# Will this change to a Trainium2 kernel pass its check?

The kernel runs 3 model parts in a row (tinyllama, hgrn, minicpm2) on the 8 cores of one Trainium2 chip. It is written with Tile and Bass and kept as a source tree under src/, which a build step joins into one file. The check builds it, runs it in the instruction-level simulator with the race detector on, and compares the outputs with a reference. The source before the change passes.

## The change

~~~diff
--- a/src/common/arena.py
+++ b/src/common/arena.py
@@ -4,6 +4,7 @@
 from src.common.epochs import INDEX
 ALIGN = 64
 LIMIT = 207 * 1024
+SMALL = 1024
 @dataclass(frozen=True)
 class Buf:
     name: str
@@ -21,18 +22,33 @@
         return INDEX[self.born] <= INDEX[other.dies] and INDEX[other.born] <= INDEX[self.dies]
 def each(name, shape, dtype, born, dies):
     return [Buf(f"{name}{c}", shape, dtype, born, dies) for c in range(COUNT)]
-def pack(bufs):
-    at, placed = {}, []
-    for b in sorted(bufs, key=lambda b: (INDEX[b.born] - INDEX[b.dies], -b.bytes)):
-        taken = sorted((at[p.name], at[p.name] + p.bytes) for p in placed if p.meets(b))
+def fit(order):
+    at, top, placed = {}, 0, []
+    for b in order:
         spot = 0
-        for lo, hi in taken:
+        for lo, hi in sorted((at[p.name], at[p.name] + p.bytes) for p in placed if p.meets(b)):
             if spot + b.bytes <= lo:
                 break
             spot = max(spot, hi)
         at[b.name] = spot
+        top = max(top, spot + b.bytes)
         placed.append(b)
-    top = max(at[b.name] + b.bytes for b in bufs)
+    return at, top
+def pack(bufs, rounds=600):
+    order = sorted(bufs, key=lambda b: (b.bytes < SMALL, INDEX[b.born] - INDEX[b.dies], -b.bytes))
+    large = sum(b.bytes >= SMALL for b in bufs)
+    at, top = fit(order)
+    seed = 1
+    for _ in range(rounds):
+        if top <= LIMIT:
+            break
+        seed = (seed * 1103515245 + 12345) % 2**31
+        i, j = seed // 7 % large, seed // 7919 % large
+        trial = list(order)
+        trial.insert(j, trial.pop(i))
+        found = fit(trial)
+        if found[1] <= top:
+            order, (at, top) = trial, found
     assert top <= LIMIT, f"the plan needs {top} bytes a partition"
     return at
 class Arena:
--- a/src/common/boxes.py
+++ b/src/common/boxes.py
@@ -1,23 +1,21 @@
 from src.common.arena import Buf
-from src.common.chunks import COUNT, HALF, HALVES, WIDTH
+from src.common.chunks import COUNT, HALF, WIDTH
 from src.common.types import BF16, CORES, F32, P
 HID_TILES = 8
 PLAN = [
     *[Buf(f"box{c}{i}", (P, CORES * 2 * WIDTH), BF16, "start", "end") for c in range(COUNT) for i in range(2)],
     *[Buf(f"row_box{c}{i}", (CORES, WIDTH), F32, "start", "end") for c in range(COUNT) for i in range(2)],
-    *[Buf(f"y_box{i}", (HALF, CORES, 2 * P), BF16, "start", "end") for i in range(HALVES)],
     Buf("hid_box", (P, CORES * HID_TILES * WIDTH), BF16, "start", "end"),
 ]
 class Boxes:
     def __init__(self, arena):
         self.wide = [[arena.take(f"box{c}{i}") for i in range(2)] for c in range(COUNT)]
         self.rows = [[arena.take(f"row_box{c}{i}") for i in range(2)] for c in range(COUNT)]
-        self.y = [arena.take(f"y_box{i}") for i in range(HALVES)]
         self.hid = arena.take("hid_box")
         self.turn, self.row_turn = [0] * COUNT, [0] * COUNT
     def all(self):
         pairs = [box for kind in (self.wide, self.rows) for pair in kind for box in pair]
-        return [box[:] for box in (*pairs, *self.y, self.hid)]
+        return [box[:] for box in (*pairs, self.hid)]
     def next(self, c, width=WIDTH, parts=2):
         box = self.wide[c][self.turn[c] % 2]
         self.turn[c] += 1
@@ -26,6 +24,12 @@
         box = self.rows[c][self.row_turn[c] % 2]
         self.row_turn[c] += 1
         return box[:]
+    def outputs(self):
+        n = CORES * 2 * P
+        flat = [self.hid[0:HALF, i * n : (i + 1) * n] for i in range(CORES * HID_TILES * WIDTH // n)]
+        spare, busy = self.wide[0][(self.turn[0] + 1) % 2], self.wide[1][(self.turn[1] + 1) % 2]
+        flat += [spare[0:HALF, 0:n], busy[0:HALF, n // 2 : n + n // 2]]
+        return [x.rearrange("p (r f) -> p r f", r=CORES) for x in flat]
     def hidden(self, first, tiles):
         lo, n = first * CORES * WIDTH, tiles * CORES * WIDTH
         return self.hid[:, lo : lo + n].rearrange("p (r i t) -> p r i t", r=CORES, i=tiles)
--- a/src/common/outputs.py
+++ b/src/common/outputs.py
@@ -1,16 +1,22 @@
+from src.common.arena import each
 from src.common.chunks import HALF, HALVES, WIDTH
 from src.common.types import BF16, P
-def send(kit, c, y, tok, out):
-    nc = kit.nc
-    ps = kit.bank("tr", [HALF, HALVES, 2, P], dtype=BF16)
-    for i in range(HALVES):
-        for j in range(2):
-            nc.tensor.transpose(ps[:, i, j, :], y[:, j, i * HALF : (i + 1) * HALF], kit.consts.ident[:])
-    nc.scalar.copy(tok[:], ps[:].rearrange("p i j f -> p i (j f)"))
-    owners = out.shape[-1] // (2 * P)
-    for i, got in enumerate(kit.boxes.y):
-        kit.line.gather(got[:], tok[:, i, :], "R p f -> S p R f")
+PLAN = [b for layer in range(2) for b in each(f"y_tok{layer}_", (HALF, HALVES, 2 * P), BF16, "h_close", "m_close")]
+class Outputs:
+    def __init__(self, kit):
+        self.kit, self.places = kit, kit.boxes.outputs()
+    def turn(self, layer, c, y):
+        nc = self.kit.nc
+        tok = self.kit.take(f"y_tok{layer}_{c}")
+        ps = self.kit.bank("tr", [HALF, HALVES, 2, P], dtype=BF16)
+        for i in range(HALVES):
+            for j in range(2):
+                nc.tensor.transpose(ps[:, i, j, :], y[:, j, i * HALF : (i + 1) * HALF], self.kit.consts.ident[:])
+        nc.scalar.copy(tok[:], ps[:].rearrange("p i j f -> p i (j f)"))
+        return tok
+    def store(self, c, i, tok, out):
+        got, owners = self.places.pop(0), out.shape[-1] // (2 * P)
+        self.kit.line.gather(got, tok[:, i, :], "R p f -> S p R f")
         lo = c * WIDTH + i * HALF
-        store = nc.sync.dma_start(out=out[lo : lo + HALF, :].rearrange("p (r f) -> p r f", r=owners), in_=got[:, 0:owners, :])
-    return store
+        self.kit.nc.sync.dma_start(out=out[lo : lo + HALF, :].rearrange("p (r f) -> p r f", r=owners), in_=got[:, 0:owners, :])
 
--- a/src/hgrn/close.py
+++ /dev/null
@@ -1,4 +0,0 @@
-from src.common import outputs
-def store(kit, c):
-    return outputs.send(kit, c, kit.kept["h_y"][c], kit.take(f"h_y_tok{c}"), kit.outs[1])
-
--- a/src/hgrn/enter.py
+++ b/src/hgrn/enter.py
@@ -1,17 +1,21 @@
 from src.common import norms
 from src.common.exchange import ROWS
 from src.common.types import ACT
-def run(kit, c):
+def prepare(kit, c):
     nc = kit.nc
     y = kit.kept["t_y"][c]
-    gy, sq, ss = (kit.take(f"h_{name}{c}") for name in ("gy", "sq0", "ss0"))
+    gy, sq = kit.take(f"h_gy{c}"), kit.take(f"h_sq0{c}")
     nc.scalar.activation(sq[:], y[:], ACT.Square)
     for j in range(2):
         nc.vector.tensor_scalar_mul(gy[:, j, :], y[:, j, :], kit.vectors.col("h_g_a", j))
+    kit.kept["h_ready"] = (gy, sq)
+def send(kit, c):
+    (gy, sq), ss = kit.kept.pop("h_ready"), kit.take(f"h_ss0{c}")
     norms.square_sums(kit, [sq[:, j, :] for j in range(2)], ss[:])
     gy_all, ss_all = kit.boxes.next(c), kit.boxes.next_row(c)
+    kit.line.gather(gy_all, gy[:])
+    landed = kit.line.last
     kit.line.gather(ss_all, ss[:], ROWS)
-    kit.line.gather(gy_all, gy[:])
     kit.kept.setdefault("h_in", []).append((gy_all, ss_all))
-    return kit.line.last
+    return landed
 
--- a/src/hgrn/oproj.py
+++ b/src/hgrn/oproj.py
@@ -13,7 +13,7 @@
     got = kit.boxes.next(c)[0:CT]
     kit.line.gather(got, kit.kept["h_mixT"][c][:])
     kit.kept.setdefault("h_mix_all", []).append(got)
-def run(kit, c, after=None):
+def run(kit, c):
     nc = kit.nc
     w, mix, y = kit.kept["h_w_o"], kit.kept["h_mix_all"][c], kit.kept["t_y"][c]
     t = mix.shape[-1]
@@ -25,10 +25,10 @@
         nc.vector.scalar_tensor_tensor(x1[:, j, :], ps[:, j, :], kit.vectors.col("h_b_o", j), y[:, j, :], ALU.add, ALU.add)
         nc.vector.tensor_scalar_mul(gx[:, j, :], x1[:, j, :], kit.vectors.col("h_g_m", j))
     nc.scalar.activation(sq[:], x1[:], ACT.Square)
+    gx_all, ss_all = kit.boxes.next(c), kit.boxes.next_row(c)
+    kit.line.gather(gx_all, gx[:])
     norms.square_sums(kit, [sq[:, j, :] for j in range(2)], ss[:])
-    gx_all, ss_all = kit.boxes.next(c), kit.boxes.next_row(c)
     kit.line.gather(ss_all, ss[:], ROWS)
-    kit.line.gather(gx_all, gx[:], after=after)
     kit.kept.setdefault("h_x1", []).append(x1)
     kit.kept.setdefault("h_feed", []).append((gx_all, ss_all))
 
--- a/src/hgrn/plan.py
+++ b/src/hgrn/plan.py
@@ -9,24 +9,23 @@
     Buf("h_w_o", (CT, 2 * CORES, OWN), BF16, "t_attend", "h_mix"),
     *weights.bufs("h_w_gate", KT, HID, 1, "t_attend", "h_ffn"),
     *weights.bufs("h_w_up", KT, HID, 1, "t_attend", "h_ffn"),
-    *weights.bufs("h_w_down", CORES * len(HID_TILES), OWN, 1, "h_project", "h_ffn"),
+    *weights.bufs("h_w_down", CORES * len(HID_TILES), OWN, 1, "h_project", "h_close"),
     Buf("h_half_bias", (CT, 2), F32, "start", "h_mix"),
-    *each("h_gy", (P, 2, WIDTH), BF16, "t_ffn1", "h_project"),
-    *each("h_sq0", (P, 2, WIDTH), BF16, "t_ffn1", "h_project"),
-    *each("h_ss0", (1, WIDTH), F32, "t_ffn1", "h_project"),
+    *each("h_gy", (P, 2, WIDTH), BF16, "t_ffn1", "h_mix"),
+    *each("h_sq0", (P, 2, WIDTH), BF16, "t_ffn1", "h_mix"),
+    *each("h_ss0", (1, WIDTH), F32, "t_ffn1", "h_mix"),
     *each("h_rstd0_col", (HALF, HALVES), F32, "h_project", "h_mix"),
     *each("h_rstd0", (P, WIDTH), F32, "h_project", "h_mix"),
     *[Buf(f"h_{name}{m}", (CT, 3 if name == "pre" else 1, WIDTH), F32, "h_project", "h_mix") for m in range(2) for name in SCRATCH],
     *[b for m in range(2) for b in each(f"h_trail{m}_", (CT, 1, WIDTH), F32, "h_project", "h_mix")],
     *each("h_mixT", (CT, 2, WIDTH), BF16, "h_project", "h_mix"),
     *each("h_x1", (P, 2, WIDTH), F32, "h_mix", "h_close"),
-    *each("h_sq", (P, 2, WIDTH), BF16, "h_mix", "h_mix"),
+    *each("h_sq", (P, 2, WIDTH), BF16, "h_mix", "h_ffn"),
     *each("h_gx", (P, 2, WIDTH), BF16, "h_mix", "h_ffn"),
     *each("h_ss", (1, WIDTH), F32, "h_mix", "h_ffn"),
     *each("h_rstd_col", (HALF, HALVES), F32, "h_ffn", "h_ffn"),
     *each("h_rstd", (P, WIDTH), F32, "h_ffn", "h_ffn"),
-    *each("h_hid", (P, len(HID_TILES), WIDTH), BF16, "h_ffn", "h_ffn"),
-    *each("h_y", (P, 2, WIDTH), BF16, "h_ffn", "m_ffn"),
-    *each("h_y_tok", (HALF, HALVES, OWN), BF16, "m_attend", "m_ffn"),
+    *each("h_hid", (P, len(HID_TILES), WIDTH), BF16, "h_ffn", "h_close"),
+    *each("h_y", (P, 2, WIDTH), BF16, "h_ffn", "m_close"),
 ]
 
--- a/src/hgrn/project.py
+++ b/src/hgrn/project.py
@@ -16,17 +16,20 @@
     rstd, mixT = kit.take(f"h_rstd0{c}"), kit.take(f"h_mixT{c}")
     factors = norms.Factors(kit, ss_all[0:OWNERS, :], kit.take(f"h_rstd0_col{c}"), rstd, D)
     kit.kept.setdefault("h_mixT", []).append(mixT)
-    return [lambda m=m: tile(kit, c, m, gy_all, factors, mixT) for m in range(2)]
-def tile(kit, c, m, gy_all, factors, mixT):
+    banks = {}
+    out = []
+    for m in range(2):
+        out += [lambda m=m, i=i: group(kit, m, i, gy_all, factors, banks) for i in (2, 1, 0)]
+        out.append(lambda m=m: scan(kit, c, m, [banks.pop((m, i)) for i in range(3)], rstd, mixT))
+    return out
+def group(kit, m, i, gy_all, factors, banks):
     w = kit.kept["h_w_yuf"]
-    ps = [kit.bank("acc", [CT, mixT.shape[-1]]) for _ in range(3)]
-    if m == 0:
+    if m == 0 and i == 2:
         factors.sums()
-    for i in (2, 1, 0):
-        accumulate(kit.nc, ps[i][:], [(w.at(k, i * CH + m * CT, CT), gy_all[:, k // 2, k % 2, :]) for k in range(KT)])
-        if m == 0 and i == 2:
-            factors.spread()
-    scan(kit, c, m, ps, factors.out, mixT)
+    ps = banks[m, i] = kit.bank("acc", [CT, factors.out.shape[-1]])
+    accumulate(kit.nc, ps[:], [(w.at(k, i * CH + m * CT, CT), gy_all[:, k // 2, k % 2, :]) for k in range(KT)])
+    if m == 0 and i == 2:
+        factors.spread()
 def scan(kit, c, m, ps, rstd, mixT):
     nc = kit.nc
     pre, side, keep, lose, feed = (kit.arena.again(f"h_{name}{m}") for name in ("pre", "side", "keep", "lose", "feed"))
--- a/src/minicpm2/attention.py
+++ b/src/minicpm2/attention.py
@@ -1,7 +1,7 @@
 from src.common import softmax
 from src.common.types import BF16, P
 from src.minicpm2.config import E, G, HEADS, PAIRS, PAST, POS_TILES
-def run(kit):
+def scores(kit):
     nc = kit.nc
     qb, kT = kit.kept.pop("m_qb"), kit.kept.pop("m_kT")
     s = kit.bank("wide", [HEADS, 1024])
@@ -17,9 +17,10 @@
         nc.tensor.transpose(ps[:, slot, :], p[:, j * P : (j + 1) * P], kit.consts.ident[0:HEADS, 0:HEADS])
     nc.vector.tensor_copy(pT[:, 0 : POS_TILES + 1, :], ps[:])
     nc.vector.tensor_mul(diag[:, 0, :], kit.consts.ident[0:HEADS, 0:HEADS], p[:, PAST : PAST + 1].to_broadcast([HEADS, HEADS]))
-    mix(kit, pT, diag)
-def mix(kit, pT, diag):
+    kit.kept["m_weights"] = (pT, diag)
+def mix(kit):
     nc = kit.nc
+    pT, diag = kit.kept.pop("m_weights")
     values = kit.kept["m_v_sb"][:].rearrange("p b n -> p (b n)")
     ps = kit.bank("acc", [P, 3, HEADS])
     nc.tensor.matmul(ps[:, 0:2, :], kit.kept["m_v_rep"][:], diag[:], start=True, stop=False)
--- a/src/minicpm2/oproj.py
+++ b/src/minicpm2/oproj.py
@@ -6,7 +6,7 @@
 def loads(kit):
     kit.kept["m_w_o"] = w = kit.take("m_w_o")
     return [whole(w, kit.ins["minicpm2_w_o"].rearrange("(g e) n -> e g n", e=E))]
-def run(kit, after=None):
+def run(kit):
     nc = kit.nc
     w, mix, part, got = kit.kept.pop("m_w_o"), kit.take("m_mix"), kit.take("m_part"), kit.boxes.next(COUNT - 1, B, KT)
     one = kit.bank("acc", [E, B * G])
@@ -16,7 +16,7 @@
     for m in range(KT):
         accumulate(nc, ps[:, m, :], [(w[:, g, m * P : (m + 1) * P], mix[:, :, g]) for g in range(G)])
     nc.scalar.copy(part[:], ps[:])
-    kit.line.gather(got, part[:], after=after)
+    kit.line.gather(got, part[:])
     kit.kept["m_x1"] = x1 = kit.take("m_x1")
     add_parts(kit, got, kit.kept["m_x"], x1[:])
 def add_parts(kit, got, x, out):
--- a/src/minicpm2/plan.py
+++ b/src/minicpm2/plan.py
@@ -7,7 +7,7 @@
 PLAN = [
     *weights.bufs("m_k_sb", B, POS_TILES * E, CACHE_PARTS, "h_project", "h_ffn"),
     Buf("m_v_sb", (P, B, POS_TILES * E), BF16, "h_ffn", "m_attend"),
-    Buf("m_kT", (P, PAIRS, ROW), BF16, "h_ffn", "m_attend"),
+    Buf("m_kT", (P, PAIRS, ROW), BF16, "h_mix", "m_attend"),
     Buf("m_w_once", (P, KT, (G + 2) * E), BF16, "h_mix", "h_ffn"),
     Buf("m_w_qkv", (P, KT, QKV), BF16, "h_ffn", "m_qkv"),
     Buf("m_w_o", (E, G, D), BF16, "h_ffn", "m_mix"),
@@ -17,7 +17,7 @@
     Buf("m_rot", (P, P), BF16, "start", "m_qkv"),
     Buf("m_pick", (P, E), BF16, "start", "m_mix"),
     Buf("m_spread", (B, HEADS), BF16, "start", "m_attend"),
-    Buf("m_qb", (P, (PAIRS + 1) * HEADS), BF16, "h_close", "m_attend"),
+    Buf("m_qb", (P, (PAIRS + 1) * HEADS), BF16, "h_ffn", "m_attend"),
     Buf("m_sq", (P, KT, B), BF16, "m_qkv", "m_ffn"),
     Buf("m_xg", (P, KT, B), F32, "m_qkv", "m_qkv"),
     Buf("m_h", (P, KT, B), BF16, "m_qkv", "m_qkv"),
@@ -30,7 +30,7 @@
     Buf("m_top", (HEADS, 1), F32, "m_attend", "m_attend"),
     Buf("m_sum", (HEADS, 1), F32, "m_attend", "m_attend"),
     Buf("m_pT", (P, POS_TILES + 3, HEADS), BF16, "m_attend", "m_attend"),
-    Buf("m_diag", (HEADS, 2, HEADS), BF16, "h_close", "m_attend"),
+    Buf("m_diag", (HEADS, 2, HEADS), BF16, "h_ffn", "m_attend"),
     Buf("m_halves", (P, HEADS), BF16, "m_attend", "m_mix"),
     Buf("m_mix", (E, B, G), BF16, "m_mix", "m_mix"),
     Buf("m_part", (P, KT, B), BF16, "m_mix", "m_ffn"),
--- a/src/schedule.py
+++ b/src/schedule.py
@@ -1,13 +1,13 @@
-from src.common import boxes, consts, steps, workspace
+from src.common import boxes, consts, outputs, steps, workspace
 from src.common.arena import Arena
 from src.common.banks import Banks
 from src.common.chunks import COUNT
 from src.common.evac import Evac
 from src.common.exchange import Line
 from src.common.kit import Kit
+from src.common.outputs import Outputs
 from src.common.stream import Stream
 from src.common.types import PE
-from src.hgrn import close as h_close
 from src.hgrn import enter as h_enter
 from src.hgrn import ffn as h_ffn
 from src.hgrn import oproj as h_oproj
@@ -23,7 +23,6 @@
 from src.minicpm2 import qkv as m_qkv
 from src.minicpm2 import setup as m_setup
 from src.tinyllama import attention as t_attention
-from src.tinyllama import close as t_close
 from src.tinyllama import embed as t_embed
 from src.tinyllama import ffn as t_ffn
 from src.tinyllama import oproj as t_oproj
@@ -31,7 +30,7 @@
 from src.tinyllama import qkv as t_qkv
 from src.tinyllama import vectors as t_vectors
 def run(tc, ins, outs):
-    plan = [*consts.PLAN, *workspace.PLAN, *boxes.PLAN, *t_plan.PLAN, *h_plan.PLAN, *m_plan.PLAN]
+    plan = [*consts.PLAN, *workspace.PLAN, *boxes.PLAN, *outputs.PLAN, *t_plan.PLAN, *h_plan.PLAN, *m_plan.PLAN]
     with tc.sbuf_pool(name="arena", bufs=1) as sbuf, tc.psum_pool(name="banks", bufs=1) as psum:
         arena = Arena(sbuf, plan)
         mail = boxes.Boxes(arena)
@@ -71,46 +70,54 @@
     for c in range(COUNT):
         mark = t_oproj.run(kit, c)
     push(late[6:] + t_ffn.down_loads(kit), after=mark)
-    steps.run(t_ffn.gate_up(kit, 0).wave_steps(4))
-    second = t_ffn.gate_up(kit, 1)
-    tail = second.steps()
-    steps.run(tail[:1])
+    wave = t_ffn.gate_up(kit, 0).wave_steps(4)
+    steps.run(wave[:1])
     push(h_project.loads(kit) + h_oproj.loads(kit) + h_ffn.loads(kit))
-    steps.run(t_ffn.down(kit, 0))
-    second.hold = h_enter.run(kit, 0)
-    steps.run(tail[1:])
-    push(m_cache.key_loads(kit))
-    steps.run(t_ffn.down(kit, 1))
+    steps.run(wave[1:])
 def second_layer(kit):
     push = kit.stream.push
-    push(h_ffn.down_loads(kit))
+    ahead = t_ffn.gate_up(kit, 1)
+    tail = ahead.steps()
+    steps.run(tail[:1])
+    steps.run(t_ffn.down(kit, 0))
+    h_enter.prepare(kit, 0)
+    steps.run(tail[1:2])
+    ahead.hold = h_enter.send(kit, 0)
+    steps.run(tail[2:])
+    push(h_ffn.down_loads(kit) + m_cache.key_loads(kit) + m_qkv.loads(kit))
     steps.run(h_project.steps(kit, 0))
     h_oproj.send(kit, 0)
-    h_enter.run(kit, 1)
-    stored = t_close.store(kit, 0)
-    h_oproj.run(kit, 0, after=stored)
+    steps.run(t_ffn.down(kit, 1))
+    h_enter.prepare(kit, 1)
+    h_oproj.run(kit, 0)
+    h_enter.send(kit, 1)
+    m_cache.turn_keys(kit, Evac(kit.nc), range(0, 4))
     steps.run(h_project.steps(kit, 1))
     h_oproj.send(kit, 1)
-    push(m_qkv.loads(kit) + m_cache.value_loads(kit))
-    steps.run(h_ffn.gate_up(kit, 0).steps())
-    stored = t_close.store(kit, 1)
-    h_oproj.run(kit, 1)
-    m_cache.turn_keys(kit, Evac(kit.nc))
+    push(m_cache.value_loads(kit))
     m_setup.blanks(kit)
     m_qkv.double(kit)
-    second = h_ffn.gate_up(kit, 1)
-    second.hold = stored
-    steps.run(second.steps())
+    steps.run(h_ffn.gate_up(kit, 0).steps())
+    h_oproj.run(kit, 1)
     steps.run(h_ffn.down(kit, 0))
+    m_cache.turn_keys(kit, Evac(kit.nc), range(4, 12))
+    steps.run(h_ffn.gate_up(kit, 1).steps())
+    push(m_oproj.loads(kit) + m_ffn.loads(kit))
     steps.run(h_ffn.down(kit, 1))
-    push(m_oproj.loads(kit) + m_ffn.loads(kit))
 def third_layer(kit):
     m_qkv.enter(kit)
+    done = Outputs(kit)
+    toks = [[done.turn(layer, c, kit.kept[name][c]) for c in range(COUNT)] for layer, name in enumerate(("t_y", "h_y"))]
     m_qkv.run(kit)
-    m_attention.run(kit)
-    stored = h_close.store(kit, 0)
-    m_oproj.run(kit, after=stored)
+    m_attention.scores(kit)
+    for c in range(COUNT):
+        for i in range(2):
+            done.store(c, i, toks[0][c], kit.outs[0])
+    m_attention.mix(kit)
+    m_oproj.run(kit)
+    for c in range(COUNT):
+        for i in range(2):
+            done.store(c, i, toks[1][c], kit.outs[1])
     m_ffn.run(kit)
-    h_close.store(kit, 1)
     m_close.run(kit)
 
--- a/src/tinyllama/close.py
+++ /dev/null
@@ -1,4 +0,0 @@
-from src.common import outputs
-def store(kit, c):
-    return outputs.send(kit, c, kit.kept["t_y"][c], kit.take(f"t_y_tok{c}"), kit.outs[0])
-
--- a/src/tinyllama/oproj.py
+++ b/src/tinyllama/oproj.py
@@ -29,10 +29,10 @@
     nc.scalar.activation(sq[:], ps[:], ACT.Square)
     for j in range(2):
         nc.vector.tensor_scalar_mul(gx[:, j, :], ps[:, j, :], kit.vectors.col("t_g_m", j))
+    gx_all, ss_all = kit.boxes.next(c), kit.boxes.next_row(c)
+    kit.line.gather(gx_all, gx[:])
     norms.square_sums(kit, [sq[:, j, :] for j in range(2)], ss[:])
-    gx_all, ss_all = kit.boxes.next(c), kit.boxes.next_row(c)
     kit.line.gather(ss_all, ss[:], ROWS)
-    kit.line.gather(gx_all, gx[:])
     kit.kept.setdefault("t_x1", []).append(x1)
     kit.kept.setdefault("t_feed", []).append((gx_all, ss_all))
     return first
--- a/src/tinyllama/plan.py
+++ b/src/tinyllama/plan.py
@@ -35,9 +35,8 @@
     *each("t_rstd", (P, WIDTH), F32, "t_ffn", "t_ffn1"),
     *weights.bufs("t_w_gate", KT, HID, GU_PARTS, "start", "t_ffn1"),
     *weights.bufs("t_w_up", KT, HID, GU_PARTS, "start", "t_ffn1"),
-    *weights.bufs("t_w_down", CORES * len(HID_TILES), OWN, 2, "start", "t_ffn1"),
-    *each("t_hid", (P, len(HID_TILES), WIDTH), BF16, "t_ffn", "t_ffn1"),
-    *each("t_y", (P, 2, WIDTH), BF16, "t_ffn1", "h_mix"),
-    *each("t_y_tok", (HALF, HALVES, OWN), BF16, "h_project", "h_mix"),
+    *weights.bufs("t_w_down", CORES * len(HID_TILES), OWN, 2, "start", "h_project"),
+    *each("t_hid", (P, len(HID_TILES), WIDTH), BF16, "t_ffn", "h_project"),
+    *each("t_y", (P, 2, WIDTH), BF16, "t_ffn", "m_close"),
 ]
 
~~~

## Review

The change drops the y boxes and reorders gathers. This look opens the schedule before the change: in which order do the phases and pushes run?

~~~text
$ cat -n src/schedule.py | sed -n '30,109p'
30	from src.tinyllama import plan as t_plan
31	from src.tinyllama import qkv as t_qkv
32	from src.tinyllama import vectors as t_vectors
33	def run(tc, ins, outs):
34	    plan = [*consts.PLAN, *workspace.PLAN, *boxes.PLAN, *t_plan.PLAN, *h_plan.PLAN, *m_plan.PLAN]
35	    with tc.sbuf_pool(name="arena", bufs=1) as sbuf, tc.psum_pool(name="banks", bufs=1) as psum:
36	        arena = Arena(sbuf, plan)
37	        mail = boxes.Boxes(arena)
38	        kit = Kit(tc, tc.nc, ins, outs, arena, Banks(psum), Stream(tc), mail, Line(tc, mail.all()))
39	        with tc.manual_schedule(engines={PE}):
40	            first_loads(kit)
41	            first_layer(kit)
42	            second_layer(kit)
43	            third_layer(kit)
44	def first_loads(kit):
45	    push = kit.stream.push
46	    push(t_embed.loads(kit))
47	    kit.start()
48	    t_embed.small_loads(kit)
49	    push(t_qkv.loads(kit) + t_oproj.loads(kit))
50	    t_vectors.add(kit)
51	    h_vectors.add(kit)
52	    m_setup.vectors(kit)
53	def first_layer(kit):
54	    push = kit.stream.push
55	    t_embed.run(kit)
56	    t_qkv.run(kit)
57	    late = t_ffn.loads(kit)
58	    push(late[:6])
59	    kit.vectors.finish()
60	    h_project.biases(kit)
61	    m_setup.matrices(kit)
62	    t_attention.start(kit)
63	    t_attention.scores(kit, 0)
64	    t_attention.scores(kit, 1)
65	    t_attention.mix(kit, 0)
66	    t_attention.scores(kit, 2)
67	    t_attention.mix(kit, 1)
68	    t_oproj.send(kit, 0)
69	    t_attention.mix(kit, 2)
70	    t_oproj.send(kit, 1)
71	    for c in range(COUNT):
72	        mark = t_oproj.run(kit, c)
73	    push(late[6:] + t_ffn.down_loads(kit), after=mark)
74	    steps.run(t_ffn.gate_up(kit, 0).wave_steps(4))
75	    second = t_ffn.gate_up(kit, 1)
76	    tail = second.steps()
77	    steps.run(tail[:1])
78	    push(h_project.loads(kit) + h_oproj.loads(kit) + h_ffn.loads(kit))
79	    steps.run(t_ffn.down(kit, 0))
80	    second.hold = h_enter.run(kit, 0)
81	    steps.run(tail[1:])
82	    push(m_cache.key_loads(kit))
83	    steps.run(t_ffn.down(kit, 1))
84	def second_layer(kit):
85	    push = kit.stream.push
86	    push(h_ffn.down_loads(kit))
87	    steps.run(h_project.steps(kit, 0))
88	    h_oproj.send(kit, 0)
89	    h_enter.run(kit, 1)
90	    stored = t_close.store(kit, 0)
91	    h_oproj.run(kit, 0, after=stored)
92	    steps.run(h_project.steps(kit, 1))
93	    h_oproj.send(kit, 1)
94	    push(m_qkv.loads(kit) + m_cache.value_loads(kit))
95	    steps.run(h_ffn.gate_up(kit, 0).steps())
96	    stored = t_close.store(kit, 1)
97	    h_oproj.run(kit, 1)
98	    m_cache.turn_keys(kit, Evac(kit.nc))
99	    m_setup.blanks(kit)
100	    m_qkv.double(kit)
101	    second = h_ffn.gate_up(kit, 1)
102	    second.hold = stored
103	    steps.run(second.steps())
104	    steps.run(h_ffn.down(kit, 0))
105	    steps.run(h_ffn.down(kit, 1))
106	    push(m_oproj.loads(kit) + m_ffn.loads(kit))
107	def third_layer(kit):
108	    m_qkv.enter(kit)
109	    m_qkv.run(kit)
~~~

The schedule shows the phases under manual_schedule for PE. The new output slices need the box sizes. This look prints the small shared modules' constants: what are COUNT, HALF, HALVES and WIDTH?

~~~text
$ grep -rnE 'INDEX|EPOCHS|^(COUNT|HALF|HALVES|WIDTH|STARTS|P|CORES|D|KT|OWN|HID|CT|CH|B|HID_TILES|T)\b.*=|^[A-Z_, ]+ = ' src
src/minicpm2/config.py:2:B = 24
src/minicpm2/config.py:3:PAIRS = 12
src/minicpm2/config.py:4:D = 1536
src/minicpm2/config.py:5:KT = 12
src/minicpm2/config.py:6:G = 3
src/minicpm2/config.py:7:E = 64
src/minicpm2/config.py:8:PAST = 640
src/minicpm2/config.py:9:POS_TILES = 5
src/minicpm2/config.py:10:CACHE_PARTS = 4
src/minicpm2/config.py:11:HEADS = B * G
src/minicpm2/config.py:12:HID = 480
src/minicpm2/config.py:13:HID_TILES = 4
src/minicpm2/config.py:14:SCALE = 0.125
src/minicpm2/config.py:15:DEPTH = 0.194
src/minicpm2/config.py:16:OWNERS = 6
src/minicpm2/config.py:17:SHARDS = {
src/minicpm2/plan.py:5:ROW = PAST + 1
src/minicpm2/plan.py:6:QKV = G * 2 * E + 2 * E + E
src/minicpm2/plan.py:7:PLAN = [
src/minicpm2/ffn.py:7:STARTS = [*range(0, (HID_TILES - 1) * P, P), HID - P]
src/minicpm2/ffn.py:8:SKIP = (HID_TILES - 1) * P - STARTS[-1]
src/minicpm2/qkv.py:8:Q, K = G * 2 * E, 2 * E
src/common/arena.py:4:from src.common.epochs import INDEX
src/common/arena.py:5:ALIGN = 64
src/common/arena.py:6:LIMIT = 207 * 1024
src/common/arena.py:21:        return INDEX[self.born] <= INDEX[other.dies] and INDEX[other.born] <= INDEX[self.dies]
src/common/arena.py:26:    for b in sorted(bufs, key=lambda b: (INDEX[b.born] - INDEX[b.dies], -b.bytes)):
src/common/banks.py:2:BANK_BYTES = 2048
src/common/banks.py:3:RINGS = {"acc": (0, 1, 2, 3, 4, 5), "wide": (0, 2, 4), "tr": (6, 7)}
src/common/stream.py:3:RING = 24
src/common/stream.py:4:SYNC = mybir.DependencyInfo(mybir.DependencyClass.Sync, mybir.DependencyReason.DATA)
src/common/epochs.py:1:ORDER = (
src/common/epochs.py:19:INDEX = {name: i for i, name in enumerate(ORDER)}
src/common/consts.py:3:MASKED = -1.0e30
src/common/consts.py:4:PLAN = [
src/common/chunks.py:1:TOKENS = 384
src/common/chunks.py:2:COUNT = 2
src/common/chunks.py:3:WIDTH = TOKENS // COUNT
src/common/chunks.py:4:HALF = 96
src/common/chunks.py:5:HALVES = WIDTH // HALF
(86 lines in all)
~~~

chunks.py gives COUNT 2, HALF 96. Does the exchange wait for peers before a gather lands in a reused box, and with which semaphores?

~~~text
$ cat -n src/common/exchange.py | sed -n '1,80p'
1	from src.common.stream import SYNC
2	from src.common.types import CORES
3	CHIP = [list(range(CORES))]
4	MOVES = 48
5	SPREAD = "R p j t -> S p R j t"
6	ROWS = "R p t -> S (R p) t"
7	class Line:
8	    def __init__(self, tc, boxes):
9	        self.tc = tc
10	        with tc.collective(replica_groups=CHIP, shared_outs=boxes, sems=MOVES, stream="line") as self.cc:
11	            self.cc.wait_entry_barrier(synchronizes=boxes)
12	            self.free = list(self.cc.sems)
13	    def gather(self, dst, src, pattern=SPREAD, after=None):
14	        sem = self.free.pop(0)
15	        inc = self.cc.remote_dma_broadcast_einops(dst, src, remote_sem=sem, repeat=pattern)
16	        if after is not None:
17	            self.tc.add_manual_dep(self.cc.last_trigger.ins, after.ins.name, SYNC, reason="the receivers' buffer is free by then")
18	        self.last = self.cc.wait_inc(sem, inc, acquire=[dst])
~~~

The exchange starts with one entry barrier, then each gather takes one of 48 semaphores and names it, with its own count, in a wait_inc that acquires the destination. The diff stores outputs in slices of hid_box and of the wide boxes. This look prints the boxes before the change: how do turns, hidden slices and next behave, so that the new slices can be placed?

~~~text
$ cat -n src/common/boxes.py | sed -n '1,40p'
1	from src.common.arena import Buf
2	from src.common.chunks import COUNT, HALF, HALVES, WIDTH
3	from src.common.types import BF16, CORES, F32, P
4	HID_TILES = 8
5	PLAN = [
6	    *[Buf(f"box{c}{i}", (P, CORES * 2 * WIDTH), BF16, "start", "end") for c in range(COUNT) for i in range(2)],
7	    *[Buf(f"row_box{c}{i}", (CORES, WIDTH), F32, "start", "end") for c in range(COUNT) for i in range(2)],
8	    *[Buf(f"y_box{i}", (HALF, CORES, 2 * P), BF16, "start", "end") for i in range(HALVES)],
9	    Buf("hid_box", (P, CORES * HID_TILES * WIDTH), BF16, "start", "end"),
10	]
11	class Boxes:
12	    def __init__(self, arena):
13	        self.wide = [[arena.take(f"box{c}{i}") for i in range(2)] for c in range(COUNT)]
14	        self.rows = [[arena.take(f"row_box{c}{i}") for i in range(2)] for c in range(COUNT)]
15	        self.y = [arena.take(f"y_box{i}") for i in range(HALVES)]
16	        self.hid = arena.take("hid_box")
17	        self.turn, self.row_turn = [0] * COUNT, [0] * COUNT
18	    def all(self):
19	        pairs = [box for kind in (self.wide, self.rows) for pair in kind for box in pair]
20	        return [box[:] for box in (*pairs, *self.y, self.hid)]
21	    def next(self, c, width=WIDTH, parts=2):
22	        box = self.wide[c][self.turn[c] % 2]
23	        self.turn[c] += 1
24	        return box[:, 0 : CORES * parts * width].rearrange("p (r j t) -> p r j t", r=CORES, j=parts)
25	    def next_row(self, c):
26	        box = self.rows[c][self.row_turn[c] % 2]
27	        self.row_turn[c] += 1
28	        return box[:]
29	    def hidden(self, first, tiles):
30	        lo, n = first * CORES * WIDTH, tiles * CORES * WIDTH
31	        return self.hid[:, lo : lo + n].rearrange("p (r i t) -> p r i t", r=CORES, i=tiles)
~~~

The exchange's lines show no handshake for a reused box besides after. This look lists each gather, box turn and hold.

~~~text
$ grep -rnE 'gather\(|boxes\.|hidden\(|hold|\.acquire|wait_inc' src
src/minicpm2/ffn.py:44:    last, got = kit.take("m_last"), kit.boxes.next(0, B, KT)
src/minicpm2/ffn.py:49:    kit.line.gather(got, last[:])
src/minicpm2/qkv.py:23:    x = kit.boxes.next(COUNT - 1, B)
src/minicpm2/qkv.py:24:    kit.line.gather(x, kit.kept["h_y"][COUNT - 1][:, :, WIDTH - B : WIDTH])
src/minicpm2/oproj.py:11:    w, mix, part, got = kit.kept.pop("m_w_o"), kit.take("m_mix"), kit.take("m_part"), kit.boxes.next(COUNT - 1, B, KT)
src/minicpm2/oproj.py:19:    kit.line.gather(got, part[:], after=after)
src/schedule.py:34:    plan = [*consts.PLAN, *workspace.PLAN, *boxes.PLAN, *t_plan.PLAN, *h_plan.PLAN, *m_plan.PLAN]
src/schedule.py:37:        mail = boxes.Boxes(arena)
src/schedule.py:80:    second.hold = h_enter.run(kit, 0)
src/schedule.py:102:    second.hold = stored
src/common/outputs.py:11:    for i, got in enumerate(kit.boxes.y):
src/common/outputs.py:12:        kit.line.gather(got[:], tok[:, i, :], "R p f -> S p R f")
src/common/boxes.py:29:    def hidden(self, first, tiles):
src/common/exchange.py:13:    def gather(self, dst, src, pattern=SPREAD, after=None):
src/common/exchange.py:18:        self.last = self.cc.wait_inc(sem, inc, acquire=[dst])
src/common/glu.py:7:        self.box, self.hold = box, None
src/common/glu.py:44:            self.kit.line.gather(self.box[:, :, i - 1 : i + 1, :], self.hid[:, i - 1 : i + 1, :], after=self.hold)
src/tinyllama/ffn.py:27:    return kit.boxes.hidden(0, len(HID_TILES))
src/tinyllama/oproj.py:15:    got = kit.boxes.next(c)
src/tinyllama/oproj.py:16:    kit.line.gather(got, kit.kept["t_mixT"][c][:])
src/tinyllama/oproj.py:33:    gx_all, ss_all = kit.boxes.next(c), kit.boxes.next_row(c)
src/tinyllama/oproj.py:34:    kit.line.gather(ss_all, ss[:], ROWS)
src/tinyllama/oproj.py:35:    kit.line.gather(gx_all, gx[:])
src/hgrn/enter.py:12:    gy_all, ss_all = kit.boxes.next(c), kit.boxes.next_row(c)
src/hgrn/enter.py:13:    kit.line.gather(ss_all, ss[:], ROWS)
src/hgrn/enter.py:14:    kit.line.gather(gy_all, gy[:])
src/hgrn/ffn.py:20:    return kit.boxes.hidden(c * len(HID_TILES), len(HID_TILES))
src/hgrn/oproj.py:13:    got = kit.boxes.next(c)[0:CT]
src/hgrn/oproj.py:14:    kit.line.gather(got, kit.kept["h_mixT"][c][:])
src/hgrn/oproj.py:29:    gx_all, ss_all = kit.boxes.next(c), kit.boxes.next_row(c)
src/hgrn/oproj.py:30:    kit.line.gather(ss_all, ss[:], ROWS)
src/hgrn/oproj.py:31:    kit.line.gather(gx_all, gx[:], after=after)
~~~

Box reuse also needs the library's side. This look asks where remote_dma_broadcast_einops, wait_inc, last_trigger and the entry barrier are defined in the libraries.

~~~text
$ grep -rnE 'def (remote_dma_broadcast_einops|wait_inc|wait_entry_barrier|last_trigger|collective|manual_schedule|add_manual_dep|remote_dma_broadcast)|shared_outs' lib/concourse
(library or docs, not printed)
~~~

The greps show every gather: the boxes come from next or next_row in the oproj, enter, qkv and minicpm2 ffn files, outputs.py line 12 gathers into the y boxes, and glu.py line 44 gathers hidden tiles with hold; tile.py lines 727 and 952 define the library side. This look asks how wave_steps and steps split, and how often glu.py gathers.

~~~text
$ cat -n src/common/glu.py | sed -n '1,75p'
1	from src.common import norms
2	from src.common.matmul import accumulate
3	from src.common.types import ACT, P
4	class GateUp:
5	    def __init__(self, kit, feed, weights, tiles, factors, hid, box):
6	        self.kit, self.feed, self.weights, self.tiles, self.factors, self.hid = kit, feed, weights, tiles, factors, hid
7	        self.box, self.hold = box, None
8	    def steps(self):
9	        return [lambda i=i: self.tile(i) for i in range(len(self.tiles))]
10	    def wave_steps(self, parts):
11	        return [*[lambda n=n: self.wave(n, parts) for n in range(parts)], self.settle]
12	    def wave(self, n, parts):
13	        nc, t = self.kit.nc, self.hid.shape[-1]
14	        if n == 0:
15	            self.banks = [self.kit.bank("acc", [P, 2, t]) for _ in self.tiles]
16	            self.factors.sums()
17	        lo, hi = len(self.feed) * n // parts, len(self.feed) * (n + 1) // parts
18	        for ps, (first, m) in zip(self.banks, self.tiles):
19	            for at, (k, rows, x) in enumerate(self.feed[lo:hi], lo):
20	                for half, w in enumerate(self.weights):
21	                    nc.tensor.matmul(ps[0:m, half, :], w.at(k, first, m, rows), x, start=at == half == 0, stop=at == len(self.feed) - 1, skip_group_check=True)
22	        if n == 0:
23	            self.factors.spread()
24	    def settle(self):
25	        for i, ps in enumerate(self.banks):
26	            self.leave(i, ps)
27	    def tile(self, i):
28	        nc, (lo, m), t = self.kit.nc, self.tiles[i], self.hid.shape[-1]
29	        if i == 0:
30	            self.factors.sums()
31	        ps = self.kit.bank("acc", [P, 2, t])
32	        for half, w in enumerate(self.weights):
33	            accumulate(nc, ps[0:m, half, :], [(w.at(k, lo, m, rows), x) for k, rows, x in self.feed])
34	        if i == 0:
35	            self.factors.spread()
36	        self.leave(i, ps)
37	    def leave(self, i, ps):
38	        nc, m, t = self.kit.nc, self.tiles[i][1], self.hid.shape[-1]
39	        both, act = self.kit.glu_work(i)
40	        nc.vector.tensor_mul(both[0:m], ps[0:m], self.factors.out[0:m].unsqueeze(1).to_broadcast([m, 2, t]))
41	        nc.scalar.activation(act[0:m], both[0:m, 0, :], ACT.Silu)
42	        nc.vector.tensor_mul(self.hid[0:m, i, :], act[0:m], both[0:m, 1, :])
43	        if i % 2:
44	            self.kit.line.gather(self.box[:, :, i - 1 : i + 1, :], self.hid[:, i - 1 : i + 1, :], after=self.hold)
45	class Down:
46	    def __init__(self, kit, box, w_down, tiles, x1, out):
47	        self.kit, self.box, self.w, self.tiles, self.x1, self.out = kit, box, w_down, tiles, x1, out
48	    def steps(self):
49	        pairs = range(0, len(self.tiles), 2)
50	        return [*[lambda i=i: self.pair(i) for i in pairs], self.leave]
51	    def pair(self, first):
52	        nc, t, last = self.kit.nc, self.out.shape[-1], len(self.tiles)
53	        if first == 0:
54	            self.ps = self.kit.bank("acc", [P, 2, t])
55	        for r in range(self.box.shape[1]):
56	            for i in range(first, min(first + 2, last)):
57	                m = self.tiles[i][1]
58	                for j in range(2):
59	                    begin, end = first == r == i == j == 0, r == self.box.shape[1] - 1 and i == last - 1
60	                    lhsT = self.w.at(r * last + i, j * P, P, m)
61	                    nc.tensor.matmul(self.ps[:, j, :], lhsT, self.box[0:m, r, i, :], start=begin, stop=end, skip_group_check=True)
62	    def leave(self):
63	        self.kit.nc.vector.tensor_add(self.out, self.ps[:], self.x1)
~~~

In glu.py, tile i gathers when i is odd, with the hold of that moment; Down reads the box. The change runs tail[1:2] before ahead.hold is set, so tile 1's gather may have lost its wait. Does src/tinyllama/ffn.py give both chunks the same hid_box slice?

~~~text
$ cat -n src/tinyllama/ffn.py | sed -n '1,50p'
1	from src.common import glu, norms
2	from src.common.stream import Load
3	from src.common.types import CORES, P
4	from src.common.weights import Weights, rows, zipped
5	from src.tinyllama.config import D, GU_PARTS, HID_TILES, KT
6	def loads(kit):
7	    kit.kept["t_w_gu"] = pair = [Weights(kit, f"t_w_{name}", KT, GU_PARTS) for name in ("gate", "up")]
8	    return zipped(*[w.loads((0, rows(kit.ins[f"tinyllama_w_{name}"]))) for w, name in zip(pair, ("gate", "up"))])
9	def down_loads(kit):
10	    kit.kept["t_w_down"] = w = Weights(kit, "t_w_down", CORES * len(HID_TILES), 2)
11	    src = kit.ins["tinyllama_w_down"].rearrange("(r n) f -> n r f", r=CORES)
12	    out = []
13	    for part, tile in enumerate(w.tiles):
14	        by_core = tile[:].rearrange("p (r i) f -> p r i f", i=len(HID_TILES))
15	        cores = slice(part * CORES // 2, (part + 1) * CORES // 2)
16	        out.append(Load(tile, tuple((by_core[0:m, :, i, :], src[lo : lo + m, cores]) for i, (lo, m) in enumerate(HID_TILES))))
17	    return out
18	def gate_up(kit, c):
19	    gx_all, ss_all = kit.kept["t_feed"][c]
20	    rstd, hid = kit.take(f"t_rstd{c}"), kit.take(f"t_hid{c}")
21	    last, m = len(HID_TILES) - 1, HID_TILES[-1][1]
22	    kit.nc.gpsimd.memset(hid[m:P, last, :], 0.0)
23	    factors = norms.Factors(kit, ss_all, kit.take(f"t_rstd_col{c}"), rstd, D)
24	    feed = [(2 * r + j, P, gx_all[:, r, j, :]) for r in range(CORES) for j in range(2)]
25	    return glu.GateUp(kit, feed, kit.kept["t_w_gu"], HID_TILES, factors, hid, box(kit))
26	def box(kit):
27	    return kit.boxes.hidden(0, len(HID_TILES))
28	def down(kit, c):
29	    y = kit.take(f"t_y{c}")
30	    kit.kept.setdefault("t_y", []).append(y)
31	    return glu.Down(kit, box(kit), kit.kept["t_w_down"], HID_TILES, kit.kept["t_x1"][c][:], y[:]).steps()
~~~

Yes: tinyllama/ffn.py line 27 gives both chunks hidden(0, ...), so chunk 1's tile 1 gather overwrites bytes that peers read in down(0). Following the grep to tile.py line 952: does the broadcast itself wait for receivers?

~~~text
$ cat -n lib/concourse/tile.py | sed -n '950,1028p'
(library or docs, not printed)
~~~

The broadcast passes on an issue-order token and whatever _entry_barrier_wait_once returns; no per-send receiver wait showed, so hazard one (chunk 1's tile 1 gather against peers' down(0)) stays. The tile.py grep pointed to wait_inc at line 727: on which engine does it wait, and does a later trigger wait for it?

~~~text
$ cat -n lib/concourse/tile.py | sed -n '727,806p'
(library or docs, not printed)
~~~

Here wait_inc names one of the block's own semaphores without block_collective, so the marker itself executes nothing; this core's later accesses of the acquired box wait for the arrivals, and nothing seen there holds back a peer's accesses. Hazard two is outputs in hid_box: does m_qkv.enter put PE work that needs the peers' h_y ahead of the output transposes?

~~~text
$ cat -n src/minicpm2/qkv.py | sed -n '1,60p'
1	from src.common import norms
2	from src.common.chunks import COUNT, WIDTH
3	from src.common.matmul import accumulate
4	from src.common.stream import Load
5	from src.common.types import ACT, P
6	from src.common.weights import rows
7	from src.minicpm2.config import B, D, E, G, KT, OWNERS, PAIRS, PAST, SCALE
8	Q, K = G * 2 * E, 2 * E
9	def loads(kit):
10	    kit.kept["m_w_once"] = once = kit.take("m_w_once")
11	    q, k, v = (rows(kit.ins[f"minicpm2_w_{name}"]) for name in "qkv")
12	    n = G * E
13	    return [Load(once, ((once[:, :, 0:n], q), (once[:, :, n : n + E], k), (once[:, :, n + E :], v)))]
14	def double(kit):
15	    once, w = kit.kept.pop("m_w_once"), kit.take("m_w_qkv")
16	    heads = once[:, :, 0 : (G + 1) * E].rearrange("p k (g e) -> p k g e", e=E)
17	    twice = w[:, :, 0 : Q + K].rearrange("p k (g d e) -> p k g d e", g=G + 1, d=2)
18	    for d in range(2):
19	        kit.nc.gpsimd.tensor_copy(twice[:, :, :, d, :], heads)
20	    kit.nc.gpsimd.tensor_copy(w[:, :, Q + K :], once[:, :, (G + 1) * E :])
21	    kit.kept["m_w_qkv"] = w
22	def enter(kit):
23	    x = kit.boxes.next(COUNT - 1, B)
24	    kit.line.gather(x, kit.kept["h_y"][COUNT - 1][:, :, WIDTH - B : WIDTH])
25	    kit.kept["m_x"] = x[:, 0:OWNERS].rearrange("p r j t -> p (r j) t")
26	def run(kit):
27	    nc = kit.nc
28	    x, w = kit.kept["m_x"], kit.kept.pop("m_w_qkv")
29	    rot = kit.kept["m_mats"][0]
30	    sq, xg, h, rstd = (kit.take(f"m_{name}") for name in ("sq", "xg", "h", "rstd"))
31	    nc.scalar.activation(sq[:], x, ACT.Square)
32	    ps = kit.bank("acc", [B, 1])
33	    accumulate(nc, ps[:], [(sq[:, k, :], kit.consts.ones_col[:]) for k in range(KT)])
34	    nc.vector.tensor_mul(xg[:], x, kit.vectors.cols_of("m_g_a", KT).unsqueeze(2).to_broadcast([P, KT, B]))
35	    col = kit.take("m_rstd_col")
36	    norms.finish(kit, col[:], ps[:], 1.0 / D)
37	    norms.spread(kit, col[:], rstd[:])
38	    nc.vector.tensor_mul(h[:], xg[:], rstd[:].unsqueeze(1).to_broadcast([P, KT, B]))
39	    raw, turned = kit.take("m_raw"), kit.bank("acc", [P, G + 1, B])
40	    ps = kit.bank("acc", [P, G + 1, B])
41	    for g in range(G + 1):
42	        accumulate(nc, ps[:, g, :], [(w[:, k, g * P : (g + 1) * P], h[:, k, :]) for k in range(KT)])
43	    nc.scalar.mul(raw[:, 0:G, :], ps[:, 0:G, :], SCALE)
44	    nc.vector.tensor_copy(raw[:, G, :], ps[:, G, :])
45	    nc.tensor.matmul(turned[:], rot[:], raw[:], start=True, stop=True)
46	    place(kit, turned)
47	    values(kit, h, w)
48	def place(kit, turned):
49	    nc, qb, kT = kit.nc, kit.kept["m_qb"], kit.kept["m_kT"]
50	    slots = qb[:].rearrange("p (i s) -> p i s", s=2 * G * (PAIRS + 1))
51	    for half in range(2):
52	        part = slice(E * half, E * half + E)
53	        src = turned[part].rearrange("p g (i d) -> p d i g", d=2)[:, half]
54	        nc.vector.tensor_copy(slots[part, :, G * half : G * half + G], src[:, :, 0:G])
55	        nc.vector.tensor_copy(kT[part, :, PAST], src[:, :, G])
56	def values(kit, h, w):
57	    nc = kit.nc
58	    v_new, v_rep = kit.take("m_v_new"), kit.take("m_v_rep")
59	    ps = kit.bank("acc", [B, E])
60	    accumulate(nc, ps[:], [(h[:, k, :], w[:, k, Q + K :]) for k in range(KT)])
~~~

enter only gathers, so layer-0 output transposes do not need the peers' h_y; the gather of (c 1, i 1) into hid columns 6144 to 8192 (6144 = 3*2048) stays open as hazard two. For hazard one: does steps.run call each step at once, before ahead.hold is assigned?

~~~text
$ grep -rnE . src/common/steps.py
1:def run(steps):
2:    for step in steps:
3:        step()
4:def weave(steps, at):
5:    out = []
6:    for i, step in enumerate(steps):
7:        out.append(step)
8:        out += at.get(i, [])
9:    return out
~~~

steps.run calls each step at once, so tail[1:2] gathers while ahead.hold is still None. Hazard one therefore fires on the read lines; hazard two stays open. Does the check report a data race?

## Verdict

1. The change runs tail[1:2] of chunk 1's gate_up before ahead.hold = h_enter.send(kit, 0). steps.run calls at once; glu.py line 44 gathers after the odd tile 1 with after=None.
2. tinyllama/ffn.py line 27 gives both chunks the same hid_box slice. That gather overwrites on every peer what its down(0) reads (glu.py line 61).
3. Before, second.hold (schedule.py line 80) was set ahead of tail[1:]. Its wait for the peers' gy, computed from t_y[0], proved their down(0) finished.
4. Now the PE order covers only this core's down(0). No line read orders this gather after a peer's down(0) reads; exchange.py waits for the entry barrier at line 11, ahead of all gathers. A peer can still be reading. This weighs most: data race between the remote write and a peer's matmul read.
5. Output gather (c 1, i 1) of layer 0 takes hid columns 6144 to 8192, inside h down(1)'s half. m_qkv.enter has no PE work, so its order after the peers' reads was not proved: open, likely also a race at worst.
6. Wide boxes: after enter the turns are 5 and 6, so the outputs use box00 columns 0 to 2048 and box11 columns 1024 to 3072; x uses 384 columns (8*2*24). These are disjoint.

Forecast: data race.

## The check

~~~text
tile_stack_tinyllama_hgrn_minicpm2.py: 46 modules, 1431 lines
E   concourse.bass_interp.WorkerRaceCondition: Worker process crashed during simulation: 5 (exit code 1), 8 (exit code 1)
E   Worker 5 raised bass_rust.RaceCondition: Multi-core race on hid_box_108: prior op issued by core 4, current op issued by core 7 (detected on core 4)
E   WRITE(hid_box_108) without proper synchronization with prior op READ(hid_box_108) which is core 4 PE instruction #1099, but this WRITE is only synchronized with core 4 PE instructions through #973.
E   Prior Instruction I-1132 :  PE Matmult out=[dt.float32@acc64_1102_set+192:[[384, 128], [1, 192]]] in=[dt.bfloat16@hid_box_108_set+8064:[[12288, 128], [1, 192]], dt.bfloat16@t_w_down.1_757_set+4736:[[6144, 128], [1, 128]]] start_tensor_calc=False stop_tensor_calc=False tile_size=(128, 128) tile_position=(0, 0) ldweights=False  layer=timed_kernel
E   Current Instruction I-1243 :  PL RemoteDMABroadcastHostgenTriggerAnt wait:S[DVE_88]>=113 out=[dt.bfloat16@hid_box_108_set:[[12288, 128], [1152, 8], [1, 384]]] in=[dt.bfloat16@t_hid1_1051_set:[[1152, 128], [1, 384]]] contiguous_bytes=768 remote_sem=134 remote_sem_name=collective_9_88 local_sem_update=SyncUpdate(sync_type='semaphore', id=196, ant_name='DMAHOSTGEN2_88', update_mode='sem-add-imm', update_value=16, update_reg=None) src_stride_d=0 src_stride_i=262144 src_stride_j=0 dst_stride_s=2304 dst_stride_i=262144 dst_stride_j=0 dim_i=128 dim_j=1 dst_shared=False cce=0 cce_dtype=0 replica_group_size=8 port_peer_only=False  layer=timed_kernel
E   Prior READ AP: PhysicalAccessPattern(ap=[[12288, 128], [1, 192]], offset=8064, dtype=dt.bfloat16, dynamic_ap_info=None, memref='hid_box_108', memsetref='hid_box_108_set', shape_register=None, bass_ap=None)
E   Current WRITE AP: PhysicalAccessPattern(ap=[[12288, 128], [1, 384]], offset=8064, dtype=dt.bfloat16, dynamic_ap_info=None, memref='hid_box_108', memsetref='hid_box_108_set', shape_register=None, bass_ap=None)
E   Shadow view of prior READ:1013
E   Shadow view of current WRITE:919
E   Prior Instruction Traceback:
E     File "test_sim_stack_tinyllama_hgrn_minicpm2.py", line 1161, in test_tile_stack_tinyllama_hgrn_minicpm2
E       _rtest()
E     File "test_sim_stack_tinyllama_hgrn_minicpm2.py", line 867, in test_tile_stack_tinyllama_hgrn_minicpm2
E       _ret = tile_stack_tinyllama_hgrn_minicpm2_kernel(tc, ins, outs)
E     File "src/main.py:8, in tile_stack_tinyllama_hgrn_minicpm2_kernel
E       schedule__run(tc, ins, outs)
E     File "src/schedule.py:41, in schedule__run
E       schedule__second_layer(kit)
E     File "src/schedule.py:82, in schedule__second_layer
E       common_steps__run(tinyllama_ffn__down(kit, 0))
E     File "src/common/steps.py:3, in common_steps__run
E       step()
E     File "src/common/glu.py:50, in <lambda>
E       return [*[lambda i=i: self.pair(i) for i in pairs], self.leave]
E     File "src/common/glu.py:61, in pair
E       nc.tensor.matmul(self.ps[:, j, :], lhsT, self.box[0:m, r, i, :], start=begin, stop=end, skip_group_check=True)
E   Current Instruction Traceback:
E     File "test_sim_stack_tinyllama_hgrn_minicpm2.py", line 1161, in test_tile_stack_tinyllama_hgrn_minicpm2
E       _rtest()
E     File "test_sim_stack_tinyllama_hgrn_minicpm2.py", line 867, in test_tile_stack_tinyllama_hgrn_minicpm2
E       _ret = tile_stack_tinyllama_hgrn_minicpm2_kernel(tc, ins, outs)
E     File "src/main.py:8, in tile_stack_tinyllama_hgrn_minicpm2_kernel
E       schedule__run(tc, ins, outs)
E     File "src/schedule.py:41, in schedule__run
E       schedule__second_layer(kit)
E     File "src/schedule.py:84, in schedule__second_layer
E       common_steps__run(tail[1:2])
E     File "src/common/steps.py:3, in common_steps__run
E       step()
E     File "src/common/glu.py:9, in <lambda>
...
E       trigger = self.tc.nc.gpsimd.remote_dma_broadcast_einops(
E     File "concourse/bass.py", line 830, in remote_dma_broadcast_einops
E   (The other workers' errors are in this exception's `raised`, and on stderr.)
1 failed
~~~

## Finding the cause

The check reported the race of hazard one: tail[1:2] at schedule.py line 84 writes hid_box on core 4, and the write is not synchronized with a read of core 4's down(0). Which accesses and schedule lines does check.log print besides this pair?

~~~text
$ grep -rnE 'Multi-core race|without proper synchronization|schedule.py:8[0-9]|schedule.py:1[0-9][0-9]' check.log
31:bass_rust.RaceCondition: Multi-core race on hid_box_108: prior op issued by core 4, current op issued by core 7 (detected on core 4)
105:bass_rust.RaceCondition: Multi-core race on hid_box_108: prior op issued by core 7, current op issued by core 4 (detected on core 7)
178:E   Worker 5 raised bass_rust.RaceCondition: Multi-core race on hid_box_108: prior op issued by core 4, current op issued by core 7 (detected on core 4)
179:E   WRITE(hid_box_108) without proper synchronization with prior op READ(hid_box_108) which is core 4 PE instruction #1099, but this WRITE is only synchronized with core 4 PE instructions through #973.
199:E     File "src/schedule.py:82, in schedule__second_layer
218:E     File "src/schedule.py:84, in schedule__second_layer
~~~

The cure needs exact lines of the changed src/hgrn/enter.py. Which lines send gy and which send the row sums, and could the gy gather be issued in prepare, before tail[1:2]?

~~~text
$ cat -n src/hgrn/enter.py | sed -n '1,25p'
1	from src.common import norms
2	from src.common.exchange import ROWS
3	from src.common.types import ACT
4	def prepare(kit, c):
5	    nc = kit.nc
6	    y = kit.kept["t_y"][c]
7	    gy, sq = kit.take(f"h_gy{c}"), kit.take(f"h_sq0{c}")
8	    nc.scalar.activation(sq[:], y[:], ACT.Square)
9	    for j in range(2):
10	        nc.vector.tensor_scalar_mul(gy[:, j, :], y[:, j, :], kit.vectors.col("h_g_a", j))
11	    kit.kept["h_ready"] = (gy, sq)
12	def send(kit, c):
13	    (gy, sq), ss = kit.kept.pop("h_ready"), kit.take(f"h_ss0{c}")
14	    norms.square_sums(kit, [sq[:, j, :] for j in range(2)], ss[:])
15	    gy_all, ss_all = kit.boxes.next(c), kit.boxes.next_row(c)
16	    kit.line.gather(gy_all, gy[:])
17	    landed = kit.line.last
18	    kit.line.gather(ss_all, ss[:], ROWS)
19	    kit.kept.setdefault("h_in", []).append((gy_all, ss_all))
20	    return landed
~~~

The cure also touches the changed schedule. Where do the printed lines of second_layer and third_layer call prepare and send and set the hold?

~~~text
$ cat -n src/schedule.py | sed -n '72,124p'
72	    push(late[6:] + t_ffn.down_loads(kit), after=mark)
73	    wave = t_ffn.gate_up(kit, 0).wave_steps(4)
74	    steps.run(wave[:1])
75	    push(h_project.loads(kit) + h_oproj.loads(kit) + h_ffn.loads(kit))
76	    steps.run(wave[1:])
77	def second_layer(kit):
78	    push = kit.stream.push
79	    ahead = t_ffn.gate_up(kit, 1)
80	    tail = ahead.steps()
81	    steps.run(tail[:1])
82	    steps.run(t_ffn.down(kit, 0))
83	    h_enter.prepare(kit, 0)
84	    steps.run(tail[1:2])
85	    ahead.hold = h_enter.send(kit, 0)
86	    steps.run(tail[2:])
87	    push(h_ffn.down_loads(kit) + m_cache.key_loads(kit) + m_qkv.loads(kit))
88	    steps.run(h_project.steps(kit, 0))
89	    h_oproj.send(kit, 0)
90	    steps.run(t_ffn.down(kit, 1))
91	    h_enter.prepare(kit, 1)
92	    h_oproj.run(kit, 0)
93	    h_enter.send(kit, 1)
94	    m_cache.turn_keys(kit, Evac(kit.nc), range(0, 4))
95	    steps.run(h_project.steps(kit, 1))
96	    h_oproj.send(kit, 1)
97	    push(m_cache.value_loads(kit))
98	    m_setup.blanks(kit)
99	    m_qkv.double(kit)
100	    steps.run(h_ffn.gate_up(kit, 0).steps())
101	    h_oproj.run(kit, 1)
102	    steps.run(h_ffn.down(kit, 0))
103	    m_cache.turn_keys(kit, Evac(kit.nc), range(4, 12))
104	    steps.run(h_ffn.gate_up(kit, 1).steps())
105	    push(m_oproj.loads(kit) + m_ffn.loads(kit))
106	    steps.run(h_ffn.down(kit, 1))
107	def third_layer(kit):
108	    m_qkv.enter(kit)
109	    done = Outputs(kit)
110	    toks = [[done.turn(layer, c, kit.kept[name][c]) for c in range(COUNT)] for layer, name in enumerate(("t_y", "h_y"))]
111	    m_qkv.run(kit)
112	    m_attention.scores(kit)
113	    for c in range(COUNT):
114	        for i in range(2):
115	            done.store(c, i, toks[0][c], kit.outs[0])
116	    m_attention.mix(kit)
117	    m_oproj.run(kit)
118	    for c in range(COUNT):
119	        for i in range(2):
120	            done.store(c, i, toks[1][c], kit.outs[1])
121	    m_ffn.run(kit)
122	    m_close.run(kit)
~~~

check.log reports races on hid_box in both directions between cores 4 and 7; the schedule lines printed belong to the one detected on core 4: down(0) at schedule.py line 82 against tail[1:2] at line 84. gy needs no PE work of send, so its gather can move to prepare. Does the check pass once the hold is set before tail[1:2]?

The message names hid_box: core 7's broadcast from t_hid1, issued by tail[1:2] (schedule.py line 84), writes core 4's box without synchronization with the prior read by core 4's down(0) matmul (line 82, glu.py line 61); the write is synchronized with core 4's PE instructions only through 973, and the read is 1099. Both chunks use hidden(0, 6 tiles), and glu.py line 44 gathers after tile 1 with self.hold, which the change assigns only at line 85. Before, the hold on the peers' gy was set ahead of tail[1:]. The gy gather needs only gy, ready in prepare, so issuing it there lets the hold stand before tile 1.

~~~diff
--- a/src/hgrn/enter.py
+++ b/src/hgrn/enter.py
@@ -8,14 +8,14 @@
     nc.scalar.activation(sq[:], y[:], ACT.Square)
     for j in range(2):
         nc.vector.tensor_scalar_mul(gy[:, j, :], y[:, j, :], kit.vectors.col("h_g_a", j))
-    kit.kept["h_ready"] = (gy, sq)
+    gy_all = kit.boxes.next(c)
+    kit.line.gather(gy_all, gy[:])
+    kit.kept["h_ready"] = (gy_all, sq)
+    return kit.line.last
 def send(kit, c):
-    (gy, sq), ss = kit.kept.pop("h_ready"), kit.take(f"h_ss0{c}")
+    (gy_all, sq), ss = kit.kept.pop("h_ready"), kit.take(f"h_ss0{c}")
     norms.square_sums(kit, [sq[:, j, :] for j in range(2)], ss[:])
-    gy_all, ss_all = kit.boxes.next(c), kit.boxes.next_row(c)
-    kit.line.gather(gy_all, gy[:])
-    landed = kit.line.last
+    ss_all = kit.boxes.next_row(c)
     kit.line.gather(ss_all, ss[:], ROWS)
     kit.kept.setdefault("h_in", []).append((gy_all, ss_all))
-    return landed
 
--- a/src/schedule.py
+++ b/src/schedule.py
@@ -80,9 +80,9 @@
     tail = ahead.steps()
     steps.run(tail[:1])
     steps.run(t_ffn.down(kit, 0))
-    h_enter.prepare(kit, 0)
+    ahead.hold = h_enter.prepare(kit, 0)
     steps.run(tail[1:2])
-    ahead.hold = h_enter.send(kit, 0)
+    h_enter.send(kit, 0)
     steps.run(tail[2:])
     push(h_ffn.down_loads(kit) + m_cache.key_loads(kit) + m_qkv.loads(kit))
     steps.run(h_project.steps(kit, 0))
~~~

The race between tail[1:2] and down(0) on hid_box should go away, since each chunk 1 gather waits for the peers' gy. The kernel likely passes; the risk left is a race of the layer-0 output gather into hid_box with a peer's h down(1).

~~~text
tile_stack_tinyllama_hgrn_minicpm2.py: 46 modules, 1431 lines
Relative error of output 0 in the simulator: 4.725e-03
Relative error of output 1 in the simulator: 6.317e-03
Relative error of output 2 in the simulator: 6.108e-03
1 passed
~~~

The fix was run again with one part left out at a time (lines of the changed kernel):
- src/hgrn/enter.py:11: needed; without it: E   IndexError: too many indices for AP: access pattern is 3-dimensional, but 4 were indexed
- src/hgrn/enter.py:13: needed; without it: E   NameError: name 'gy_all' is not defined
- src/hgrn/enter.py:15: needed; without it: E   NameError: name 'gy' is not defined
- src/hgrn/enter.py:20: needed; without it: E   NameError: name 'landed' is not defined
- src/schedule.py:83: needed; without it: E   concourse.bass_interp.WorkerRaceCondition: Worker process crashed during simulation: 1 (exit code 1), 2 (exit code 1), 3 (exit code 1), 4 (exit code 1), 5 (exit code 1), 6 (exit code 1), 7 (exit c
- src/schedule.py:85: not needed, the check passes without it.

What is left of the fix, which passes:

~~~diff
--- a/src/hgrn/enter.py
+++ b/src/hgrn/enter.py
@@ -8,14 +8,14 @@
     nc.scalar.activation(sq[:], y[:], ACT.Square)
     for j in range(2):
         nc.vector.tensor_scalar_mul(gy[:, j, :], y[:, j, :], kit.vectors.col("h_g_a", j))
-    kit.kept["h_ready"] = (gy, sq)
+    gy_all = kit.boxes.next(c)
+    kit.line.gather(gy_all, gy[:])
+    kit.kept["h_ready"] = (gy_all, sq)
+    return kit.line.last
 def send(kit, c):
-    (gy, sq), ss = kit.kept.pop("h_ready"), kit.take(f"h_ss0{c}")
+    (gy_all, sq), ss = kit.kept.pop("h_ready"), kit.take(f"h_ss0{c}")
     norms.square_sums(kit, [sq[:, j, :] for j in range(2)], ss[:])
-    gy_all, ss_all = kit.boxes.next(c), kit.boxes.next_row(c)
-    kit.line.gather(gy_all, gy[:])
-    landed = kit.line.last
+    ss_all = kit.boxes.next_row(c)
     kit.line.gather(ss_all, ss[:], ROWS)
     kit.kept.setdefault("h_in", []).append((gy_all, ss_all))
-    return landed
 
--- a/src/schedule.py
+++ b/src/schedule.py
@@ -80,7 +80,7 @@
     tail = ahead.steps()
     steps.run(tail[:1])
     steps.run(t_ffn.down(kit, 0))
-    h_enter.prepare(kit, 0)
+    ahead.hold = h_enter.prepare(kit, 0)
     steps.run(tail[1:2])
     ahead.hold = h_enter.send(kit, 0)
     steps.run(tail[2:])
~~~

## Why

Both chunks of tinyllama's gate_up and down use the same hid_box slice. The change ran tail[1:2] before assigning ahead.hold, so glu.py line 44 sent chunk 1's first hidden gather with after=None. The check raised RaceCondition: core 7's write from t_hid1 into core 4's hid_box was synchronized with core 4's PE instructions through #973 only, while the down(0) matmul reading it was #1099. Gathering gy in prepare and setting the hold from it before tail[1:2] passed; with only schedule.py line 83 left out, the gy gather staying in prepare, a WorkerRaceCondition came back, its printed line cut before any tile name. In these runs, chunk 1's reuse of hid_box held where its first hidden gather waited for the peers' gy, computed from their down(0) results, and a race was reported where that gather had no hold.

Read before the verdict: src/schedule.py:30-109, src/common/exchange.py:1-80, src/common/boxes.py:1-40, src/common/glu.py:1-75, src/tinyllama/ffn.py:1-50, lib/concourse/tile.py:950-1028, lib/concourse/tile.py:727-806, src/minicpm2/qkv.py:1-60.
